# Will this change to a Trainium2 kernel pass its check?

The kernel runs 3 model parts in a row (falcon, hunyuan, whisper) on the 8 cores of one Trainium2 chip. It is written with Tile and Bass and kept as a source tree under src/, which a build step joins into one file. The check builds it, runs it in the instruction-level simulator with the race detector on, and compares the outputs with a reference. The source before the change passes.

## The change

~~~diff
--- a/src/common/arena.py
+++ b/src/common/arena.py
@@ -18,19 +18,19 @@
     at: int
     banks: int = 1
     bufs: int = 1
-def pack(bufs, stages, limit=SBUF_BYTES, tries=2000):
+def pack(bufs, stages, limit=SBUF_BYTES, tries=3000):
     order = {s: i for i, s in enumerate(stages)}
     spans = {b.name: (order[b.first], order[b.last]) for b in bufs}
     sizes = {b.name: -(-b.size // ALIGN) * ALIGN * b.bufs for b in bufs}
+    dice = random.Random(0)
+    weight = {b: sizes[b] * (100 if spans[b] == (0, len(stages) - 1) else 1) for b in sizes}
     best = None
-    for n in range(tries):
-        dice = random.Random(n)
-        weight = {b.name: sizes[b.name] * (1 + (n > 0) * dice.random()) for b in bufs}
-        whole = {b.name: spans[b.name][1] - spans[b.name][0] >= len(stages) - 1 for b in bufs}
-        where = _place(sorted(sizes, key=lambda b: (not whole[b], -weight[b], b)), sizes, spans)
+    for _ in range(tries):
+        tried = {b: w * (1 + (best is not None) * (dice.random() - 0.5)) for b, w in weight.items()}
+        where = _place(sorted(sizes, key=lambda b: (-tried[b], b)), sizes, spans)
         peak = max(where[b] + sizes[b] for b in where)
-        if best is None or peak < best[0]:
-            best = peak, where
+        if best is None or peak <= best[0]:
+            best, weight = (peak, where), tried
         if peak <= limit:
             break
     assert best[0] <= limit, f"arena: needs {best[0]} bytes of {limit}"
--- a/src/common/pipeline.py
+++ b/src/common/pipeline.py
@@ -8,6 +8,7 @@
         self.steps = dict.fromkeys(self.sems, 0)
         self.loads = {}
         self.used = {}
+        self.owed = 0
         self.done, self.last = {}, {}
     def __enter__(self):
         self.critical = self.env.tc.tile_critical(done=self.done)
@@ -36,12 +37,12 @@
             self.env.nc.tensor.wait_ge(self.env.stream.loaded[load.slot], load.count)
     def used_up(self, load, step):
         self.used[load.slot] = step
+        self.env.stream.release(load)
     def refill(self, count=1):
         stream, sync = self.env.stream, self.env.nc.sync
-        for _ in range(count):
-            if not stream.pending:
-                return
-            load = stream.pending.popleft()
+        self.owed += count
+        while self.owed and (load := stream.next_load()):
+            self.owed -= 1
             self.wait(sync, "pe", self.used.get(load.slot, 0))
             for where, src in load.parts:
                 sync.dma_start(out=where(load.view), in_=src).then_inc(stream.loaded[load.slot], 16)
@@ -62,7 +63,8 @@
             for k, (a, b) in enumerate(pairs):
                 mm = nc.tensor.matmul(ps, lhsT=a, rhs=b, start=k == 0, stop=k == len(pairs) - 1)
             at = s.step("pe", mm, load.view, *rhs)
-            s.used_up(load, at)
+            if t % per_load == per_load - 1:
+                s.used_up(load, at)
             s.wait(nc.scalar, "pe", at)
             s.step("act", nc.scalar.activation(out=out(t), in_=ps, func=func, bias=bias(t)), ps, out(t), bias(t))
             s.refill(refills(t))
@@ -81,7 +83,8 @@
                 mm = nc.tensor.matmul(out, lhsT=a, rhs=b, start=t == 0 and not started, stop=t == last_tile)
                 views += [out, a]
             at = s.step("pe", mm, *views)
-            s.used_up(load, at)
+            if t % per_load == per_load - 1:
+                s.used_up(load, at)
             s.refill(refills(t))
         if finish:
             finish(s, at)
--- a/src/common/stream.py
+++ b/src/common/stream.py
@@ -3,37 +3,48 @@
 from src.common.types import BF
 SLOT = 8192
 SLOTS = 8
-def bufs(first, last):
-    return [Buf(f"w.slot{i}", SLOT, first, last) for i in range(SLOTS)]
+MORE = 10
+def bufs(first, last, more_until):
+    return [Buf(f"w.slot{i}", SLOT, first, last if i < SLOTS else more_until) for i in range(MORE)]
 class Load:
-    def __init__(self, stream, number, shape, parts):
-        self.slot = number % SLOTS
-        self.tile = stream.tiles[self.slot]
+    def __init__(self, shape, parts, limit):
+        self.shape, self.parts, self.limit = shape, parts, limit
+        self.slot = self.view = None
+        self.section, self.count = None, 0
+    def take(self, slot, tile):
         count = 1
-        for n in shape[1:]:
+        for n in self.shape[1:]:
             count *= n
-        names = "abcd"[: len(shape) - 1]
-        flat = self.tile[0 : shape[0], 0:count]
-        self.view = flat.rearrange(f"p ({' '.join(names)}) -> p {' '.join(names)}", **dict(zip(names, shape[1:])))
-        self.parts = parts
-        self.section, self.count = None, 0
+        names = "abcd"[: len(self.shape) - 1]
+        flat = tile[0 : self.shape[0], 0:count]
+        self.slot = slot
+        self.view = flat.rearrange(f"p ({' '.join(names)}) -> p {' '.join(names)}", **dict(zip(names, self.shape[1:])))
     def __getitem__(self, index):
         return self.view[index]
 class Stream:
     def __init__(self, env):
         self.env = env
-        self.tiles = [env.tile(f"w.slot{i}", [128, SLOT // 2], BF) for i in range(SLOTS)]
-        self.loaded = [env.tc.alloc_semaphore(f"loaded{i}") for i in range(SLOTS)]
-        self.planned, self.pending = 0, deque()
-    def plan(self, shape, *parts):
+        self.tiles = [env.tile(f"w.slot{i}", [128, SLOT // 2], BF) for i in range(MORE)]
+        self.loaded = [env.tc.alloc_semaphore(f"loaded{i}") for i in range(MORE)]
+        self.free, self.pending = deque(range(MORE)), deque()
+    def plan(self, shape, *parts, slots=SLOTS):
         parts = [p if isinstance(p, tuple) else (lambda view: view, p) for p in parts]
-        load = Load(self, self.planned, shape, parts)
-        self.planned += 1
-        self.pending.append(load)
+        self.pending.append(Load(shape, parts, slots))
+        return self.pending[-1]
+    def next_load(self):
+        slots = [s for s in self.free if self.pending and s < self.pending[0].limit]
+        if not slots:
+            return None
+        load, slot = self.pending.popleft(), slots[0]
+        self.free.remove(slot)
+        load.take(slot, self.tiles[slot])
         return load
+    def release(self, *loads):
+        self.free.extend(load.slot for load in loads)
     def issue(self, count):
         for _ in range(count):
-            load = self.pending.popleft()
+            load = self.next_load()
+            assert load, "stream: no load or no slot"
             for where, src in load.parts:
                 self.fill(where(load.view), src)
     def fill(self, part, src):
--- a/src/falcon/mlp.py
+++ b/src/falcon/mlp.py
@@ -1,13 +1,14 @@
 from src.common.exchange import swap_with_pair
 from src.common.pipeline import contract, expand
+from src.common.stream import MORE, SLOTS
 from src.common.types import ACT, ALU, BF, F32
 from src.falcon import config as C
 PASSES = ((0, 1024, 4), (1024, 512, 8), (1536, 512, 8))
 def plan_loads(env):
     up, down, plan = env.ins["falcon_w_up"], env.ins["falcon_w_down"], env.stream.plan
-    env.kept["f.w_up"] = [plan([128, C.KT, 256], up[:, 256 * m : 256 * m + 256].rearrange("(k p) c -> p k c", p=128)) for m in range(C.FT // 2)]
+    env.kept["f.w_up"] = [plan([128, C.KT, 256], up[:, 256 * m : 256 * m + 256].rearrange("(k p) c -> p k c", p=128), slots=MORE) for m in range(C.FT // 2)]
     env.kept["f.w_down"] = [
-        [plan([128, k, width], down[128 * m : 128 * (m + k), at : at + width].rearrange("(k p) c -> p k c", p=128)) for m in range(0, C.FT, k)]
+        [plan([128, k, width], down[128 * m : 128 * (m + k), at : at + width].rearrange("(k p) c -> p k c", p=128), slots=SLOTS if at else MORE) for m in range(0, C.FT, k)]
         for at, width, k in PASSES
     ]
 def up(env, first, last):
--- a/src/falcon/out.py
+++ b/src/falcon/out.py
@@ -1,11 +1,12 @@
 from src.common.exchange import swap_with_pair
 from src.common.norms import RowStats, center_scale
+from src.common.stream import MORE
 from src.common.transpose import to_columns
 from src.common.types import ALU, BF, F32
 from src.falcon import config as C
 def plan_loads(env):
     w = env.ins["falcon_w_o"].rearrange("(r j p) c -> j p r c", j=2, p=128)
-    env.kept["f.w_o"] = [env.stream.plan([128, 2, C.D], w[j, :, 2 * s : 2 * s + 2, :]) for j in range(2) for s in range(4)]
+    env.kept["f.w_o"] = [env.stream.plan([128, 2, C.D], w[j, :, 2 * s : 2 * s + 2, :], slots=MORE) for j in range(2) for s in range(4)]
 def first_half(env):
     kept = env.kept
     kept["f.o"] = [env.bank(f"f.o{c}", [128, 512], F32) for c in range(4)]
@@ -14,6 +15,7 @@
     for i, group in enumerate(groups):
         for ps, (lhsT, rhs) in zip(kept["f.o"], group):
             env.nc.tensor.matmul(ps[:], lhsT=lhsT, rhs=rhs, start=i == 0, stop=False)
+    env.stream.release(*kept["f.w_o"][:4])
 def run(env):
     nc, kept = env.nc, env.kept
     xo = kept["f.xo"]
@@ -24,6 +26,7 @@
             nc.tensor.matmul(ps[:], lhsT=lhsT, rhs=rhs, start=False, stop=i == 7)
         nc.vector.tensor_tensor(out=x2[:, _side(c)], in0=ps[:], in1=xo[:, _side(c)], op=ALU.add)
         stats.add(c, x2[:, _side(c)])
+    env.stream.release(*kept["f.w_o"][4:])
 def _side(c):
     return slice(512 * c, 512 * c + 512)
 def _heads(env, j, c):
--- a/src/falcon/plan.py
+++ b/src/falcon/plan.py
@@ -1,29 +1,29 @@
 from src.common.arena import Bank, Buf
 from src.falcon import config as C
-STAGES = ["f.norm", "f.qkv", "f.attn", "f.out", "f.norm2", "f.up", "f.down", "f.end"]
+STAGES = ["f.norm", "f.qkv", "f.attn0", "f.attn1", "f.out", "f.norm2", "f.up", "f.down", "f.end"]
 BUFS = [
     Buf("f.vrows", 256, "f.norm", "f.norm"),
     Buf("f.vcols", 512, "f.norm", "f.down"),
-    Buf("f.x", 4096, "f.norm", "f.norm", bufs=4),
-    Buf("f.xn", 4096, "f.norm", "f.norm", bufs=5),
-    *(Buf(f"f.w{n}", C.KT * C.COLS * 2, "f.norm", "f.qkv" if n == "v" else "f.attn") for n in "qkv"),
+    Buf("f.x", 4096, "f.norm", "f.norm", bufs=3),
+    Buf("f.xn", 4096, "f.norm", "f.norm", bufs=4),
+    *(Buf(f"f.w{n}", C.KT * C.COLS * 2, "f.norm", "f.qkv" if n == "v" else "f.attn0") for n in "qkv"),
     Buf("f.ln.stats", 96, "f.norm", "f.norm2", bufs=2),
     Buf("f.ln.mv", 32, "f.norm", "f.norm2", bufs=3),
-    Buf("f.hT", C.KT * C.T * 2, "f.norm", "f.attn"),
-    *(Buf(f"f.{n}{h}", C.T * 2, "f.norm", "f.attn") for n in "qk" for h in range(C.HEADS)),
+    Buf("f.hT", C.KT * C.T * 2, "f.norm", "f.attn0"),
+    *(Buf(f"f.{n}{h}", C.T * 2, "f.norm", "f.attn1") for n in "qk" for h in range(C.HEADS)),
     Buf("f.alibi", 2048, "f.norm", "f.norm"),
-    Buf("f.alibi_part", 3 * 2048, "f.norm", "f.norm"),
+    Buf("f.alibi_part", 3 * 1024, "f.norm", "f.norm"),
     Buf("f.slope", 32, "f.norm", "f.norm", bufs=2),
     Buf("f.iota", 2048, "f.norm", "f.norm"),
-    Buf("f.v", C.TT * C.HEADS * (C.HD + 1) * 2, "f.norm", "f.attn"),
-    *(Buf(f"f.mz{i}", 4 * (C.ROW_MAX + 1) * 2, "f.norm", "f.attn") for i in range(3)),
-    Buf("f.early", 32, "f.attn", "f.attn", bufs=2),
-    Buf("f.p", 8 * 1024, "f.attn", "f.attn", bufs=3),
-    Buf("f.rec", 32, "f.attn", "f.attn", bufs=2),
-    Buf("f.mix", C.TT * 128 * 2, "f.attn", "f.attn", bufs=2),
-    Buf("f.mixT", 2048, "f.attn", "f.out"),
+    Buf("f.v", C.TT * C.HEADS * (C.HD + 1) * 2, "f.norm", "f.attn1"),
+    *(Buf(f"f.mz{i}", 4 * (C.ROW_MAX + 1) * 2, "f.norm", "f.attn1") for i in range(3)),
+    Buf("f.early", 32, "f.attn0", "f.attn1", bufs=2),
+    Buf("f.p", 8 * 1024, "f.attn0", "f.attn1", bufs=3),
+    Buf("f.rec", 32, "f.attn0", "f.attn1", bufs=2),
+    Buf("f.mix", C.TT * 128 * 2, "f.attn0", "f.attn1", bufs=2),
+    Buf("f.mixT", 2048, "f.attn0", "f.out"),
     *(Buf(f"f.mixG{n}", 2048, "f.norm", "f.out") for n in range(2)),
-    Buf("f.xo", 4096, "f.attn", "f.out"),
+    Buf("f.xo", 4096, "f.attn0", "f.out"),
     Buf("f.x2", 8192, "f.out", "h.norm"),
     Buf("f.xn2", 4096, "f.norm2", "f.norm2"),
     Buf("f.h2T", 2 * 4096, "f.out", "f.up"),
--- a/src/falcon/prepare.py
+++ b/src/falcon/prepare.py
@@ -24,17 +24,6 @@
     nc.scalar.dma_start(out=slope[:], in_=env.ins["falcon_slope"].rearrange("(h a) -> h a", a=1))
     slope32 = env.tile("f.slope", [C.HEADS, 1], F32)
     nc.vector.tensor_copy(out=slope32[:], in_=slope[:])
-    part = env.tile("f.alibi_part", [C.HEADS, 3, C.T], BF)
-    for a in range(0, C.T, 512):
-        place = env.tile("f.iota", [C.HEADS, 512], I32)
-        nc.gpsimd.iota(out=place[:], pattern=[[1, 512]], base=a, channel_multiplier=0)
-        term = env.tile("f.alibi", [C.HEADS, 512], F32)
-        nc.gpsimd.tensor_copy(out=term[:], in_=place[:])
-        nc.gpsimd.tensor_scalar(out=term[:], in0=term[:], scalar1=slope32[:, 0:1], scalar2=None, op0=ALU.mult)
-        for i in range(3):
-            nc.gpsimd.tensor_copy(out=part[:, i, a : a + 512], in_=term[:])
-            if i < 2:
-                nc.gpsimd.tensor_tensor(out=term[:], in0=term[:], in1=part[:, i, a : a + 512], op=ALU.subtract)
     q, k = [], []
     for h in range(C.HEADS):
         q.append(env.tile(f"f.q{h}", [128, C.T], BF))
@@ -44,8 +33,19 @@
         nc.gpsimd.memset(q[h][C.ROW_MAX : C.ROW_MAX + 1, :], 0.0)
         nc.gpsimd.memset(k[h][64:128, :], 0.0)
         nc.gpsimd.memset(k[h][C.ROW_MAX : C.ROW_MAX + 1, :], 1.0)
+    for a in range(0, C.T, 512):
+        place = env.tile("f.iota", [C.HEADS, 512], I32)
+        nc.gpsimd.iota(out=place[:], pattern=[[1, 512]], base=a, channel_multiplier=0)
+        term = env.tile("f.alibi", [C.HEADS, 512], F32)
+        nc.gpsimd.tensor_copy(out=term[:], in_=place[:])
+        nc.gpsimd.tensor_scalar(out=term[:], in0=term[:], scalar1=slope32[:, 0:1], scalar2=None, op0=ALU.mult)
+        part = env.tile("f.alibi_part", [C.HEADS, 3, 512], BF)
         for i in range(3):
-            nc.scalar.dma_start(out=k[h][C.ROW_BIAS + i : C.ROW_BIAS + i + 1, :], in_=part[h : h + 1, i, :])
+            nc.gpsimd.tensor_copy(out=part[:, i, :], in_=term[:])
+            if i < 2:
+                nc.gpsimd.tensor_tensor(out=term[:], in0=term[:], in1=part[:, i, :], op=ALU.subtract)
+        for h in range(C.HEADS):
+            nc.scalar.dma_start(out=k[h][C.ROW_BIAS : C.AUG, a : a + 512], in_=part[h : h + 1, :, :])
     v = env.tile("f.v", [128, C.TT, C.HEADS, C.HD + 1], BF)
     nc.gpsimd.memset(v[:, :, :, C.HD : C.HD + 1], 1.0)
     env.kept |= {"f.q": q, "f.k": k, "f.v": v, "f.mz": MaxColumns(env, "f.mz", [128, 4, C.ROW_MAX + 1], 3)}
--- a/src/hunyuan/mem.py
+++ b/src/hunyuan/mem.py
@@ -1,11 +1,12 @@
 from src.common.exchange import all_gather
 from src.common.headnorm import head_rms
+from src.common.stream import MORE
 from src.common.transpose import leave, to_columns
 from src.common.types import BF, F32
 from src.hunyuan import config as C
 def plan_loads(env):
     split = lambda n: env.ins[f"hunyuan_w_{n}"].rearrange("(k p) c -> p k c", p=128)
-    env.kept["h.w_ckv"] = env.stream.plan([128, 2, C.MK, C.COLS], *((lambda view, i=i: view[:, i, :, :], split(n)) for i, n in enumerate(("ck", "cv"))))
+    env.kept["h.w_ckv"] = env.stream.plan([128, 2, C.MK, C.COLS], *((lambda view, i=i: view[:, i, :, :], split(n)) for i, n in enumerate(("ck", "cv"))), slots=MORE)
 def load(env):
     mem = env.kept["h.mem"] = env.tile("h.mem", [128, 2, C.MD], BF)
     env.stream.fill(mem[:], env.ins["hunyuan_mem"].rearrange("(t p) d -> p t d", p=128))
@@ -37,6 +38,7 @@
             nc.tensor.matmul(out, lhsT=memT[:, k, 128 * t : 128 * t + 128], rhs=w[:, :, k, :], start=False, stop=k == C.MK - 1)
         leave(env, cv[:, t, :, 0 : C.HD], ps[:, 1, :, :], on_act=True)
         normed.append(head_rms(env, "h.rms", ps[:, 0, :, :], C.EPS))
+    env.stream.release(w)
     yield
     for h in range(C.MINE):
         to_columns(env, "h.ctr", ck[0 : C.HD, h, :], [k_[:, h, :] for k_ in normed], scale=kept["h.gain"][:, 1:2])
--- a/src/hunyuan/out.py
+++ b/src/hunyuan/out.py
@@ -42,6 +42,7 @@
         for out, (lhsT, rhs) in zip(ps, group):
             nc.tensor.matmul(out[:], lhsT=lhsT, rhs=rhs, start=i == 0, stop=i == len(groups) - 1)
         if i and i % C.MINE == 0:
+            env.stream.release(w[i // C.MINE - 1])
             env.stream.issue(1)
     for out, c in zip(ps, C.CHUNKS):
         nc.vector.tensor_tensor(out=x1[:, c], in0=out[:], in1=kept["h.m2"][:, c], op=ALU.mult)
@@ -67,18 +68,24 @@
             nc.tensor.transpose(out=pt[:, h, :], in_=q[:, h, :], identity=env.consts.ident[: C.N, : C.N])
         leave(env, cq[0 : C.HD, 4 * g : 4 * g + 4, :], pt[:], on_act=True)
     one_behind((lambda g=g: project(g), lambda q, g=g: turn(q, g)) for g in range(4))
+    env.stream.release(*kept["h.w_cq"])
 def cross_out(env):
     nc, kept = env.nc, env.kept
     mixT = env.tile("h.cmixT", [128, C.KT, C.N], BF)
     _transposed(env, kept["h.cmix"], mixT)
     x2 = kept["h.x2"] = env.tile("h.x2", [C.N, C.D], F32)
     stats = kept["h.stats"] = RowStats(env, "h.ln", C.N, len(C.CHUNKS))
-    for i, c in enumerate(C.CHUNKS):
-        ps = env.bank("h.cops", [C.N, c.stop - c.start], F32)
-        pairs = [env.rows.pair("h.co", C.N, c)]
-        pairs += [(mixT[:, k + j, :], kept["h.w_co"][k // 2][:, j, c]) for k, n in SLOTS for j in range(n)]
-        accumulate(env, ps[:], pairs)
-        nc.vector.tensor_tensor(out=x2[:, c], in0=ps[:], in1=kept["h.x1"][:, c], op=ALU.add)
+    ps = [env.bank(f"h.o{i}", [C.N, c.stop - c.start], F32) for i, c in enumerate(C.CHUNKS)]
+    groups = [(None, [env.rows.pair("h.co", C.N, c) for c in C.CHUNKS])]
+    groups += [(kept["h.w_co"][k // 2] if j == n - 1 else None, [(mixT[:, k + j, :], kept["h.w_co"][k // 2][:, j, c]) for c in C.CHUNKS]) for k, n in SLOTS for j in range(n)]
+    for i, (used_up, group) in enumerate(groups):
+        for out, (lhsT, rhs) in zip(ps, group):
+            nc.tensor.matmul(out[:], lhsT=lhsT, rhs=rhs, start=i == 0, stop=i == len(groups) - 1)
+        if used_up:
+            env.stream.release(used_up)
+            env.stream.issue(1)
+    for i, (out, c) in enumerate(zip(ps, C.CHUNKS)):
+        nc.vector.tensor_tensor(out=x2[:, c], in0=out[:], in1=kept["h.x1"][:, c], op=ALU.add)
         stats.add(i, x2[:, c])
 def norm2(env):
     h2T = env.tile("h.h2T", [128, 2, C.KT, C.N], BF)
--- a/src/hunyuan/plan.py
+++ b/src/hunyuan/plan.py
@@ -6,7 +6,7 @@
     Buf("h.vcols", 256, "f.qkv", "h.up"),
     Buf("h.gain", 32, "f.qkv", "h.qkv"),
     Buf("h.silu", 64, "f.norm2", "f.norm2", bufs=3),
-    Buf("h.wmod", 2 * C.KT * C.MOD, "f.attn", "f.norm2"),
+    Buf("h.wmod", 2 * C.KT * C.MOD, "f.attn1", "f.norm2"),
     Buf("h.bmod", 2112, "f.norm2", "f.norm2"),
     Buf("h.modrow", 4224, "f.norm2", "f.up"),
     Buf("h.modrows", 512, "f.up", "f.down"),
@@ -76,7 +76,6 @@
     Bank("h.crow", 0, banks=2),
     Bank("h.cC", 2, banks=2, bufs=2),
     Bank("h.cpv", 0, bufs=2),
-    Bank("h.cops", 2, bufs=2),
     Bank("h.up", 0, bufs=4),
     Bank("h.dn", 0, banks=2, bufs=2),
 ]
--- a/src/hunyuan/qkv.py
+++ b/src/hunyuan/qkv.py
@@ -27,6 +27,7 @@
     env.kept |= {"h.q": q, "h.k": k, "h.v": v, "h.mz": MaxColumns(env, "h.mz", [128, 3, C.AUG], 3)}
 def run(env):
     one_behind((lambda r=r: _multiply(env, r), lambda normed, r=r: _turn(env, r, normed)) for r in range(8))
+    env.stream.release(env.kept["h.w_qk"], env.kept["h.w_v"])
 def _multiply(env, r):
     nc, kept = env.nc, env.kept
     hG, qk, wv = kept["h.hG"], kept["h.w_qk"], kept["h.w_v"]
--- a/src/schedule.py
+++ b/src/schedule.py
@@ -33,7 +33,7 @@
 STAGES = [*f_plan.STAGES, *h_plan.STAGES, *w_plan.STAGES]
 def buffers():
     first, last = STAGES[0], STAGES[-1]
-    shared = [*consts.bufs(first, last), *biasrows.bufs(first, last), *stream.bufs(first, last)]
+    shared = [*consts.bufs(first, last), *biasrows.bufs(first, last), *stream.bufs(first, last, "f.down")]
     return [*shared, *f_plan.BUFS, *h_plan.BUFS, *w_plan.BUFS]
 def arena(tc, stack):
     return Arena(tc, stack, buffers(), [*f_plan.BANKS, *h_plan.BANKS, *w_plan.BANKS], STAGES)
@@ -66,13 +66,13 @@
     f_prepare.rows(env)
     h_prepare.run(env)
     w_prepare.run(env)
-    env.stream.issue(8)
-    h_mod.load(env)
+    env.stream.issue(10)
     f_qkv.queries_keys(env, 0, 512, 512)
     f_qkv.values(env, range(4, 8))
     f_attn.pair(env, 0)
     f_qkv.queries_keys(env, 1, 0, 512)
     f_qkv.queries_keys(env, 1, 512, 512)
+    h_mod.load(env)
     f_attn.pair(env, 1)
     h_mem.load(env)
     w_mem.load(env)
@@ -139,11 +139,8 @@
         h_cross.run(env, filler)
         run_all(filler)
         h_out.cross_out(env)
-        env.stream.issue(3)
         run_all(w_mem.piece(env, 5))
         h_out.norm2(env)
-        with behind_loads(env, env.kept["h.h2T"][:, 1, :, :]):
-            env.stream.issue(3)
         w_attn.operands(env)
         h_mlp.up(env)
         w_attn.load_self(env)
~~~

## Review

The change makes the slot of a weight load dynamic, through a free list, and re-packs the arena. What does the schedule in src/schedule.py issue and run, stage by stage?

~~~text
$ cat -n src/schedule.py | sed -n '30,109p'
30	from src.whisper import out as w_out
31	from src.whisper import plan as w_plan
32	from src.whisper import prepare as w_prepare
33	STAGES = [*f_plan.STAGES, *h_plan.STAGES, *w_plan.STAGES]
34	def buffers():
35	    first, last = STAGES[0], STAGES[-1]
36	    shared = [*consts.bufs(first, last), *biasrows.bufs(first, last), *stream.bufs(first, last)]
37	    return [*shared, *f_plan.BUFS, *h_plan.BUFS, *w_plan.BUFS]
38	def arena(tc, stack):
39	    return Arena(tc, stack, buffers(), [*f_plan.BANKS, *h_plan.BANKS, *w_plan.BANKS], STAGES)
40	def _plan_loads(env):
41	    f_out.plan_loads(env)
42	    h_mem.plan_loads(env)
43	    f_mlp.plan_loads(env)
44	    h_qkv.plan_loads(env)
45	    h_out.plan_loads(env)
46	    h_mlp.plan_loads(env)
47	def run(env):
48	    consts.build(env)
49	    env.stream = Stream(env)
50	    env.rows = BiasRows(env)
51	    _plan_loads(env)
52	    f_norm.load(env, [0, 1])
53	    f_prepare.run(env)
54	    f_qkv.load(env, "q")
55	    f_norm.load(env, [2, 3])
56	    f_qkv.load(env, "k")
57	    f_qkv.load(env, "v")
58	    f_norm.run(env, [0, 1])
59	    f_norm.run(env, [2, 3])
60	    f_norm.load(env, [4, 5, 6, 7])
61	    f_prepare.score_operands(env)
62	    f_qkv.queries_keys(env, 0, 0, 256)
63	    f_qkv.queries_keys(env, 0, 256, 256)
64	    f_qkv.values(env, range(0, 4))
65	    f_norm.run(env, [4, 5, 6, 7])
66	    f_prepare.rows(env)
67	    h_prepare.run(env)
68	    w_prepare.run(env)
69	    env.stream.issue(8)
70	    h_mod.load(env)
71	    f_qkv.queries_keys(env, 0, 512, 512)
72	    f_qkv.values(env, range(4, 8))
73	    f_attn.pair(env, 0)
74	    f_qkv.queries_keys(env, 1, 0, 512)
75	    f_qkv.queries_keys(env, 1, 512, 512)
76	    f_attn.pair(env, 1)
77	    h_mem.load(env)
78	    w_mem.load(env)
79	    w_mem.begin(env)
80	    with pe_order(env):
81	        f_out.first_half(env)
82	        env.stream.issue(4)
83	        h_mem.turn(env)
84	        f_out.run(env)
85	        mod = h_mod.run(env)
86	        next(mod)
87	        weave(f_out.norm(env), mod)
88	        run_all(mod)
89	        with behind_loads(env, env.kept["f.h2T"][:, 1, :, :]):
90	            env.stream.issue(4)
91	        h_mod.share(env)
92	        mem = h_mem.run(env)
93	        next(mem)
94	        env.stream.issue(1)
95	        f_mlp.up(env, 0, 4)
96	        run_all(mem)
97	        f_mlp.up(env, 4, 32)
98	        h_mod.fetch(env)
99	        f_mlp.down(env, 0)
100	        for i in (0, 1, 2):
101	            w_mem.fetch(env, i)
102	        h_qkv.operands(env)
103	        h_norm.begin(env)
104	        f_mlp.finish(env, 0)
105	        h_norm.add(env, 0)
106	        h_norm.add(env, 1)
107	        f_mlp.down(env, 1)
108	        f_mlp.down(env, 2, 0, 24, refill=False)
109	        h_mod.columns(env)
~~~

Lines 69 to 97 of src/schedule.py issue 8 loads before the change, which the diff makes 10, then 4, 4 and 1. What follows up to the end, so that each issue can be counted?

~~~text
$ cat -n src/schedule.py | sed -n '109,170p'
109	        h_mod.columns(env)
110	        f_mlp.finish(env, 1)
111	        h_norm.add(env, 2)
112	        h_norm.run(env)
113	        f_mlp.down(env, 2, 24, 32, refill=False)
114	        f_mlp.finish(env, 2)
115	        for i in (0, 1):
116	            run_all(w_mem.piece(env, i))
117	            w_mem.fetch(env, i + 3)
118	        with behind_sends(env, env.kept["h.hG"]):
119	            f_finish.run(env)
120	        with behind_loads(env, env.kept["h.hG"]):
121	            env.stream.issue(4)
122	        h_qkv.run(env)
123	        env.stream.issue(2)
124	        with behind_loads(env, env.kept["h.q"][0]):
125	            f_finish.store(env)
126	        h_mod.gates(env)
127	        h_cross.operands(env)
128	        filler = w_mem.piece(env, 2, on_act=False)
129	        h_attn.run(env, filler)
130	        run_all(filler)
131	        w_mem.fetch(env, 5)
132	        h_out.run(env)
133	        filler = w_mem.piece(env, 3)
134	        run_all(filler)
135	        h_out.turn(env)
136	        h_out.cross_q(env)
137	        env.stream.issue(6)
138	        filler = w_mem.piece(env, 4, on_act=False)
139	        h_cross.run(env, filler)
140	        run_all(filler)
141	        h_out.cross_out(env)
142	        env.stream.issue(3)
143	        run_all(w_mem.piece(env, 5))
144	        h_out.norm2(env)
145	        with behind_loads(env, env.kept["h.h2T"][:, 1, :, :]):
146	            env.stream.issue(3)
147	        w_attn.operands(env)
148	        h_mlp.up(env)
149	        w_attn.load_self(env)
150	        w_out.load(env)
151	        w_attn.load_cross(env)
152	        w_mlp.load(env)
153	    with pe_order(env, DVE_):
154	        for i in range(3):
155	            h_mlp.down(env, i)
156	            w_layer.take(env, i)
157	        w_layer.begin(env)
158	    w_layer.run(env)
~~~

The earlier lines of src/schedule.py gave the order as far as h_mod.columns at line 109. How does src/common/pipeline.py wait, refill and record the use of slots before the change?

~~~text
$ cat -n src/common/pipeline.py | sed -n '1,80p'
1	from src.common.types import ACT
2	class Section:
3	    def __init__(self, env):
4	        self.env = env
5	        if "sems" not in env.kept:
6	            env.kept["sems"] = {e: env.tc.alloc_semaphore(f"{e}_steps") for e in ("pe", "act", "dve")}
7	        self.sems = env.kept["sems"]
8	        self.steps = dict.fromkeys(self.sems, 0)
9	        self.loads = {}
10	        self.used = {}
11	        self.done, self.last = {}, {}
12	    def __enter__(self):
13	        self.critical = self.env.tc.tile_critical(done=self.done)
14	        self.critical.__enter__()
15	        return self
16	    def __exit__(self, *error):
17	        if error[0] is None:
18	            for tile, at in self.last.values():
19	                for sem, count in at.items():
20	                    self.done.setdefault((sem, count), []).append(tile)
21	        return self.critical.__exit__(*error)
22	    def touch(self, sem, count, *views):
23	        for view in views:
24	            tile = view.tensor.ap()
25	            self.last.setdefault(view.tensor.name, (tile, {}))[1][sem] = count
26	    def step(self, engine, instruction, *views):
27	        instruction.then_inc(self.sems[engine], 1)
28	        self.steps[engine] += 1
29	        self.touch(self.sems[engine], self.steps[engine], *views)
30	        return self.steps[engine]
31	    def wait(self, engine, other, step):
32	        if step > 0:
33	            engine.wait_ge(self.sems[other], step)
34	    def ready(self, load):
35	        if load.section is self:
36	            self.env.nc.tensor.wait_ge(self.env.stream.loaded[load.slot], load.count)
37	    def used_up(self, load, step):
38	        self.used[load.slot] = step
39	    def refill(self, count=1):
40	        stream, sync = self.env.stream, self.env.nc.sync
41	        for _ in range(count):
42	            if not stream.pending:
43	                return
44	            load = stream.pending.popleft()
45	            self.wait(sync, "pe", self.used.get(load.slot, 0))
46	            for where, src in load.parts:
47	                sync.dma_start(out=where(load.view), in_=src).then_inc(stream.loaded[load.slot], 16)
48	                self.loads[load.slot] = self.loads.get(load.slot, 0) + 16
49	            load.section, load.count = self, self.loads[load.slot]
50	            self.touch(stream.loaded[load.slot], load.count, load.view)
51	def expand(env, loads, banks, tiles, per_load, lhsT, rhs, out, func, bias, refills):
52	    nc = env.nc
53	    with Section(env) as s:
54	        for t in tiles:
55	            load = loads[t // per_load]
56	            if t % per_load == 0:
57	                s.ready(load)
58	            n = t - tiles[0]
59	            ps = banks[n % len(banks)]
60	            s.wait(nc.tensor, "act", n - len(banks) + 1)
61	            pairs = [(lhsT(load, t, k), r) for k, r in enumerate(rhs)]
62	            for k, (a, b) in enumerate(pairs):
63	                mm = nc.tensor.matmul(ps, lhsT=a, rhs=b, start=k == 0, stop=k == len(pairs) - 1)
64	            at = s.step("pe", mm, load.view, *rhs)
65	            s.used_up(load, at)
66	            s.wait(nc.scalar, "pe", at)
67	            s.step("act", nc.scalar.activation(out=out(t), in_=ps, func=func, bias=bias(t)), ps, out(t), bias(t))
68	            s.refill(refills(t))
69	def contract(env, loads, per_load, tiles, last_tile, begin, sums, refills, finish=None):
70	    nc = env.nc
71	    with Section(env) as s:
72	        for out, a, b in begin:
73	            nc.tensor.matmul(out, lhsT=a, rhs=b, start=True, stop=False)
74	            s.touch(s.sems["pe"], 1, out, a, b)
75	        for n, t in enumerate(tiles):
76	            load = loads[t // per_load]
77	            if n == 0 or t % per_load == 0:
78	                s.ready(load)
79	            views = [load.view]
80	            for out, a, b, started in sums(load, t):
~~~

Line 64 and line 65 of src/common/pipeline.py mark a slot used at each tile's step, and refill waits on that step. Which refill counts does each falcon section pass, and with which per_load?

~~~text
$ cat -n src/falcon/mlp.py | sed -n '1,70p'
1	from src.common.exchange import swap_with_pair
2	from src.common.pipeline import contract, expand
3	from src.common.types import ACT, ALU, BF, F32
4	from src.falcon import config as C
5	PASSES = ((0, 1024, 4), (1024, 512, 8), (1536, 512, 8))
6	def plan_loads(env):
7	    up, down, plan = env.ins["falcon_w_up"], env.ins["falcon_w_down"], env.stream.plan
8	    env.kept["f.w_up"] = [plan([128, C.KT, 256], up[:, 256 * m : 256 * m + 256].rearrange("(k p) c -> p k c", p=128)) for m in range(C.FT // 2)]
9	    env.kept["f.w_down"] = [
10	        [plan([128, k, width], down[128 * m : 128 * (m + k), at : at + width].rearrange("(k p) c -> p k c", p=128)) for m in range(0, C.FT, k)]
11	        for at, width, k in PASSES
12	    ]
13	def up(env, first, last):
14	    kept = env.kept
15	    h2T, cols = kept["f.h2T"], kept["f.cols"]
16	    if first == 0:
17	        kept["f.hid"] = env.tile("f.hid", [128, C.FT, 2, 128], BF)
18	    hid = kept["f.hid"]
19	    banks = [env.bank("f.up", [128, 2, 128], F32)[:] for _ in range(4)]
20	    expand(
21	        env, kept["f.w_up"], banks, range(first, last), 2,
22	        lhsT=lambda load, t, k: load[:, k, 128 * (t % 2) : 128 * (t % 2) + 128],
23	        rhs=[h2T[:, :, k, :] for k in range(C.KT)],
24	        out=lambda t: hid[:, t, :, :],
25	        func=ACT.Gelu_apprx_tanh,
26	        bias=lambda t: cols["b_up"][:, t : t + 1],
27	        refills=lambda t: t % 2,
28	    )
29	def down(env, n, first=0, last=C.FT, refill=True):
30	    nc, kept = env.nc, env.kept
31	    hid, x2 = kept["f.hid"], kept["f.x2"]
32	    at, width, k = PASSES[n]
33	    cuts = [slice(a, a + 512) for a in range(0, width, 512)]
34	    if first == 0:
35	        kept["f.dn"] = env.bank(f"f.dn{n}", [128, 2, width], F32)
36	    ps = kept["f.dn"]
37	    begin = [(ps[:, 1, c], *env.rows.pair("f.down", 128, slice(at + c.start, at + c.stop))) for c in cuts] if first == 0 else []
38	    def sums(load, t):
39	        return [(ps[:, who, c], hid[:, t, 1 - who, :], load[:, t % k, c], who == 1) for who in range(2) for c in cuts]
40	    def empty(s, step):
41	        part = kept["f.part"] = env.tile(f"f.part{n}", [128, width], BF)
42	        s.wait(nc.scalar, "pe", step)
43	        s.step("act", nc.scalar.copy(out=part[:], in_=ps[:, 0, :]), part, ps)
44	        side = x2[:, at : at + width]
45	        s.wait(nc.vector, "pe", step)
46	        s.step("dve", nc.vector.tensor_tensor(out=side, in0=ps[:, 1, :], in1=side, op=ALU.add), side, ps)
47	    contract(env, kept["f.w_down"][n], k, range(first, last), C.FT - 1, begin, sums, lambda t: int(refill and t % k == k - 1), empty if last == C.FT else None)
48	    if last == C.FT:
49	        got = kept[f"f.got{n}"] = env.tile(f"f.got{n}", [128, width], BF)
50	        swap_with_pair(env, got[:], kept["f.part"][:])
51	def finish(env, n):
52	    kept = env.kept
53	    at, width, _ = PASSES[n]
54	    side = slice(at, at + width)
55	    if n == 0:
56	        kept["f.y0"] = env.tile("f.y0", [128, C.D], BF)
57	    env.nc.vector.tensor_tensor(out=kept["f.y0"][:, side], in0=kept["f.x2"][:, side], in1=kept[f"f.got{n}"][:], op=ALU.add)
~~~

The hazards to decide include: arena size and overlap, slots beyond the first eight living only until f.down, free-list counts, and stale waits in refill. The change shows parts of src/hunyuan/out.py but not the planned loads. Which loads does it plan, and which blocks does it consume and refill?

~~~text
$ cat -n src/hunyuan/out.py | sed -n '1,80p'
1	from src.common.exchange import swap_with_pair
2	from src.common.headnorm import head_rms
3	from src.common.matmul import accumulate
4	from src.common.norms import RowStats
5	from src.common.order import one_behind
6	from src.common.transpose import leave
7	from src.common.types import ALU, BF, F32
8	from src.hunyuan import config as C
9	from src.hunyuan.norm import shifted
10	QUAD = 4 * C.HD
11	SLOTS = [(k, min(2, C.KT - k)) for k in range(0, C.KT, 2)]
12	def plan_loads(env):
13	    kept, plan, w = env.kept, env.stream.plan, env.ins["hunyuan_w_o"]
14	    kept["h.w_o"] = []
15	    for r in range(8):
16	        parts = []
17	        for h in range(C.MINE):
18	            first = C.HD * (C.MINE * r + h)
19	            rows = min(128, C.D - first)
20	            parts.append((lambda view, h=h, rows=rows: view[0:rows, h, :], w[first : first + rows, :]))
21	            if rows < 128:
22	                parts.append((lambda view, h=h, rows=rows: view[rows:128, h, :], w[0 : 128 - rows, :]))
23	        kept["h.w_o"].append(plan([128, C.MINE, C.D], *parts))
24	    for name in ("cq", "co"):
25	        w = env.ins[f"hunyuan_w_{name}"]
26	        kept[f"h.w_{name}"] = [plan([128, n, C.D], w[128 * k : 128 * (k + n), :].rearrange("(j p) c -> p j c", p=128)) for k, n in SLOTS]
27	def _transposed(env, x, out, blocks=range(C.KT)):
28	    for k in blocks:
29	        ps = env.bank("h.tr", [128, C.N], BF)
30	        env.nc.tensor.transpose(out=ps[:], in_=x[:, 128 * k : 128 * k + 128], identity=env.consts.ident[: C.N, : C.N])
31	        leave(env, out[:, k, :], ps[:], on_act=k % 2)
32	def run(env):
33	    nc, kept = env.nc, env.kept
34	    mixG, w = kept["h.mixG"], kept["h.w_o"]
35	    x1 = kept["h.x1"] = env.tile("h.x1", [C.N, C.D], F32)
36	    x1b = kept["h.x1b"] = env.tile("h.x1b", [C.N, C.D], BF)
37	    x1T = kept["h.x1T"] = env.tile("h.x1T", [128, C.KT, C.N], BF)
38	    ps = [env.bank(f"h.o{i}", [C.N, c.stop - c.start], F32) for i, c in enumerate(C.CHUNKS)]
39	    groups = [[env.rows.pair("h.o", C.N, c) for c in C.CHUNKS]]
40	    groups += [[(mixG[:, r, h, :], w[r][:, h, c]) for c in C.CHUNKS] for r in range(8) for h in range(C.MINE)]
41	    for i, group in enumerate(groups):
42	        for out, (lhsT, rhs) in zip(ps, group):
43	            nc.tensor.matmul(out[:], lhsT=lhsT, rhs=rhs, start=i == 0, stop=i == len(groups) - 1)
44	        if i and i % C.MINE == 0:
45	            env.stream.issue(1)
46	    for out, c in zip(ps, C.CHUNKS):
47	        nc.vector.tensor_tensor(out=x1[:, c], in0=out[:], in1=kept["h.m2"][:, c], op=ALU.mult)
48	        nc.vector.tensor_tensor(out=x1[:, c], in0=x1[:, c], in1=kept["f.y0"][0 : C.N, c], op=ALU.add)
49	        nc.scalar.copy(out=x1b[:, c], in_=x1[:, c])
50	def turn(env):
51	    for c in C.CHUNKS:
52	        _transposed(env, env.kept["h.x1b"], env.kept["h.x1T"], range(c.start // 128, c.stop // 128))
53	def cross_q(env):
54	    nc, kept = env.nc, env.kept
55	    x1T = kept["h.x1T"]
56	    cq = kept["h.cq"]
57	    def project(g):
58	        side = slice(QUAD * g, QUAD * g + QUAD)
59	        ps = env.bank("h.cqps", [C.N, 4, C.HD], F32)
60	        pairs = [env.rows.pair("h.cq", C.N, side)]
61	        pairs += [(x1T[:, k + j, :], kept["h.w_cq"][k // 2][:, j, side]) for k, n in SLOTS for j in range(n)]
62	        accumulate(env, ps[:].rearrange("p h d -> p (h d)"), pairs)
63	        return head_rms(env, "h.rms2", ps[:], C.EPS)
64	    def turn(q, g):
65	        pt = env.bank("h.cqT", [C.HD, 4, C.N], BF)
66	        for h in range(4):
67	            nc.tensor.transpose(out=pt[:, h, :], in_=q[:, h, :], identity=env.consts.ident[: C.N, : C.N])
68	        leave(env, cq[0 : C.HD, 4 * g : 4 * g + 4, :], pt[:], on_act=True)
69	    one_behind((lambda g=g: project(g), lambda q, g=g: turn(q, g)) for g in range(4))
70	def cross_out(env):
71	    nc, kept = env.nc, env.kept
72	    mixT = env.tile("h.cmixT", [128, C.KT, C.N], BF)
73	    _transposed(env, kept["h.cmix"], mixT)
74	    x2 = kept["h.x2"] = env.tile("h.x2", [C.N, C.D], F32)
75	    stats = kept["h.stats"] = RowStats(env, "h.ln", C.N, len(C.CHUNKS))
76	    for i, c in enumerate(C.CHUNKS):
77	        ps = env.bank("h.cops", [C.N, c.stop - c.start], F32)
78	        pairs = [env.rows.pair("h.co", C.N, c)]
79	        pairs += [(mixT[:, k + j, :], kept["h.w_co"][k // 2][:, j, c]) for k, n in SLOTS for j in range(n)]
80	        accumulate(env, ps[:], pairs)
~~~

The placement order of the arena is changed too. How does src/common/arena.py place buffers and banks, and what does a tile's offset depend on?

~~~text
$ cat -n src/common/arena.py | sed -n '1,80p'
1	import math
2	import random
3	from dataclasses import dataclass
4	import concourse.bass as bass
5	ALIGN = 32
6	BANK = 2048
7	SBUF_BYTES = 212_800
8	@dataclass(frozen=True)
9	class Buf:
10	    name: str
11	    size: int
12	    first: str
13	    last: str
14	    bufs: int = 1
15	@dataclass(frozen=True)
16	class Bank:
17	    name: str
18	    at: int
19	    banks: int = 1
20	    bufs: int = 1
21	def pack(bufs, stages, limit=SBUF_BYTES, tries=2000):
22	    order = {s: i for i, s in enumerate(stages)}
23	    spans = {b.name: (order[b.first], order[b.last]) for b in bufs}
24	    sizes = {b.name: -(-b.size // ALIGN) * ALIGN * b.bufs for b in bufs}
25	    best = None
26	    for n in range(tries):
27	        dice = random.Random(n)
28	        weight = {b.name: sizes[b.name] * (1 + (n > 0) * dice.random()) for b in bufs}
29	        whole = {b.name: spans[b.name][1] - spans[b.name][0] >= len(stages) - 1 for b in bufs}
30	        where = _place(sorted(sizes, key=lambda b: (not whole[b], -weight[b], b)), sizes, spans)
31	        peak = max(where[b] + sizes[b] for b in where)
32	        if best is None or peak < best[0]:
33	            best = peak, where
34	        if peak <= limit:
35	            break
36	    assert best[0] <= limit, f"arena: needs {best[0]} bytes of {limit}"
37	    return best[1]
38	def _place(names, sizes, spans):
39	    placed, where = [], {}
40	    for name in names:
41	        (lo, hi), size, at = spans[name], sizes[name], 0
42	        for start, end, first, last in sorted(placed):
43	            if first <= hi and lo <= last and start < at + size and at < end:
44	                at = end
45	        placed.append((at, at + size, lo, hi))
46	        where[name] = at
47	    return where
48	class Arena:
49	    def __init__(self, tc, stack, bufs, banks, stages):
50	        self.bufs = {b.name: b for b in bufs}
51	        self.banks = {b.name: b for b in banks}
52	        assert len(self.bufs) == len(bufs) and len(self.banks) == len(banks), "arena: a name is used twice"
53	        self.where = pack(bufs, stages)
54	        self.sbuf = stack.enter_context(tc.tile_pool(name="arena", bufs=1))
55	        self.psum = stack.enter_context(tc.tile_pool(name="banks", bufs=1, space=bass.MemoryType.PSUM))
56	    def tile(self, name, shape, dtype):
57	        b = self.bufs[name]
58	        size = -(-b.size // ALIGN) * ALIGN
59	        return _view(self.sbuf, name, shape, dtype, size, b.bufs, self.where[name])
60	    def bank(self, name, shape, dtype):
61	        b = self.banks[name]
62	        return _view(self.psum, name, shape, dtype, b.banks * BANK, b.bufs, b.at * BANK)
63	def _view(pool, name, shape, dtype, size, bufs, offset):
64	    count = math.prod(shape[1:])
65	    assert count * dtype_size(dtype) <= size, f"arena: {name} {shape} does not fit {size} bytes"
66	    label = name.replace(".", "_")
67	    flat = pool.tile([128, size // dtype_size(dtype)], dtype, name=label, tag=label, bufs=bufs, offset=offset)
68	    names = "abcd"[: len(shape) - 1]
69	    spread = f"p ({' '.join(names)}) -> p {' '.join(names)}"
70	    return flat[0 : shape[0], 0:count].rearrange(spread, **dict(zip(names, shape[1:])))
71	def dtype_size(dtype):
72	    return 2 if "bfloat16" in str(dtype) else 4
~~~

The hunyuan bank h.cops is removed and h.o0 onward is reused. Which banks does src/hunyuan/plan.py give them?

~~~text
$ cat -n src/hunyuan/plan.py | sed -n '1,80p'
1	from src.common.arena import Bank, Buf
2	from src.hunyuan import config as C
3	STAGES = ["h.norm", "h.qkv", "h.attn", "h.out", "h.cq", "h.cross", "h.co", "h.norm2", "h.up", "h.down", "h.end"]
4	BUFS = [
5	    Buf("h.vrows", 256, "f.qkv", "f.qkv"),
6	    Buf("h.vcols", 256, "f.qkv", "h.up"),
7	    Buf("h.gain", 32, "f.qkv", "h.qkv"),
8	    Buf("h.silu", 64, "f.norm2", "f.norm2", bufs=3),
9	    Buf("h.wmod", 2 * C.KT * C.MOD, "f.attn", "f.norm2"),
10	    Buf("h.bmod", 2112, "f.norm2", "f.norm2"),
11	    Buf("h.modrow", 4224, "f.norm2", "f.up"),
12	    Buf("h.modrows", 512, "f.up", "f.down"),
13	    Buf("h.modcols", 192, "f.up", "h.norm2"),
14	    Buf("h.m2", 4 * C.D, "h.attn", "h.out"),
15	    Buf("h.m5", 4 * C.D, "h.attn", "h.end"),
16	    Buf("h.mem", 4096, "f.out", "f.out"),
17	    Buf("h.memT", 4096, "f.out", "f.norm2"),
18	    Buf("h.ck", 1024, "f.norm2", "f.up"),
19	    Buf("h.cv", 712, "f.norm2", "f.up"),
20	    Buf("h.ckG", 8192, "f.out", "h.cross"),
21	    Buf("h.cvG", 8 * 712, "f.out", "h.cross"),
22	    Buf("h.rms.sq", 1408, "f.norm2", "h.qkv", bufs=2),
23	    Buf("h.rms.ss", 64, "f.norm2", "h.qkv", bufs=3),
24	    Buf("h.rms.out", 704, "f.norm2", "h.qkv", bufs=2),
25	    Buf("h.rms2.sq", C.D, "h.cq", "h.cq", bufs=2),
26	    Buf("h.rms2.ss", 32, "h.cq", "h.cq", bufs=2),
27	    Buf("h.rms2.out", C.D // 2, "h.cq", "h.cq", bufs=2),
28	    Buf("h.ln.stats", 96, "f.down", "h.norm2", bufs=2),
29	    Buf("h.ln.mv", 32, "f.down", "h.norm2", bufs=2),
30	    Buf("h.xn", 2 * C.D, "h.norm", "h.norm2"),
31	    Buf("h.hT", C.KT * C.N * 2, "h.norm", "h.norm"),
32	    Buf("h.hG", 8 * C.KT * C.N * 2, "f.norm2", "h.qkv"),
33	    *(Buf(f"h.{n}{h}", C.T * 2, "h.norm", "h.co" if (n, h) == ("q", 0) else "h.attn") for n in "qk" for h in range(C.MINE)),
34	    Buf("h.v", 8 * C.MINE * (C.HD + 1) * 2, "h.norm", "h.attn"),
35	    *(Buf(f"h.mz{i}", 3 * C.AUG * 2, "h.norm", "h.attn") for i in range(3)),
36	    Buf("h.p", 8 * C.T, "h.attn", "h.attn", bufs=3),
37	    Buf("h.rec", 32, "h.attn", "h.cross", bufs=2),
38	    Buf("h.mix", C.QT * C.HD * 2, "h.attn", "h.attn", bufs=2),
39	    Buf("h.mixT", 8 * C.MINE * C.N * 2, "h.norm", "h.out"),
40	    Buf("h.mixG", 8 * C.MINE * C.N * 2, "h.norm", "h.out"),
41	    Buf("h.x1", 4 * C.D, "h.out", "h.co"),
42	    Buf("h.x1b", 2 * C.D, "h.out", "h.cq"),
43	    Buf("h.x1T", C.KT * C.N * 2, "h.out", "h.cq"),
44	    Buf("h.cq", C.HEADS * C.N * 2, "h.attn", "h.cross"),
45	    Buf("h.cmz0", C.HEADS * C.AUG * 2, "h.attn", "h.cross"),
46	    Buf("h.cp", 8 * C.N * 2, "h.cross", "h.cross", bufs=4),
47	    Buf("h.cmix", 2 * C.D, "h.cross", "h.co"),
48	    Buf("h.cmixT", C.KT * C.N * 2, "h.co", "h.co"),
49	    Buf("h.x2", 4 * C.D, "h.co", "h.end"),
50	    Buf("h.h2T", 2 * C.KT * C.N * 2, "h.out", "h.up"),
51	    Buf("h.hid", C.FT * 2 * C.N * 2, "h.up", "h.down"),
52	    Buf("h.part", 1024, "h.down", "h.end", bufs=2),
53	    *(Buf(f"h.got{i}", 1024, "h.norm2", "h.end") for i in range(3)),
54	    Buf("h.ff", 2048, "h.down", "h.end", bufs=2),
55	    *(Buf(f"h.y1{i}", 1024, "h.down", "w.cross") for i in range(3)),
56	]
57	BANKS = [
58	    Bank("h.vps", 0),
59	    Bank("h.mod", 4, bufs=2),
60	    Bank("h.mtr", 6, bufs=2),
61	    Bank("h.ckv", 6, bufs=2),
62	    Bank("h.ctr", 6, bufs=2),
63	    Bank("h.tr", 0, bufs=2),
64	    Bank("h.qk", 2, bufs=2),
65	    Bank("h.vv", 4, bufs=2),
66	    Bank("h.qkT", 0, bufs=2),
67	    Bank("h.sA", 4, banks=2),
68	    Bank("h.sC", 2, bufs=2),
69	    Bank("h.pv", 0),
70	    Bank("h.row", 1),
71	    Bank("h.mt", 1),
72	    *(Bank(f"h.o{i}", 2 + i) for i in range(3)),
73	    Bank("h.cqps", 2, bufs=2),
74	    Bank("h.cqT", 4, bufs=2),
75	    Bank("h.cA", 2, banks=2, bufs=2),
76	    Bank("h.crow", 0, banks=2),
77	    Bank("h.cC", 2, banks=2, bufs=2),
78	    Bank("h.cpv", 0, bufs=2),
79	    Bank("h.cops", 2, bufs=2),
80	    Bank("h.up", 0, bufs=4),
~~~

The lines of src/hunyuan/plan.py give h.q and h.k a first stage of h.norm, yet src/schedule.py line 102 calls h_qkv.operands between two passes of f.down. How do the docs describe tiles given an explicit offset, their release and the waits against an older tile in the same bytes?

~~~text
$ grep -rnE 'offset|releas|tile_critical' docs
(library or docs, not printed)
~~~

The grep in docs pointed to lines 46 to 90 of docs/trainium-docs/programming-models/02-tile.md. What does the page say a tile over older bytes waits for?

~~~text
$ cat -n docs/trainium-docs/programming-models/02-tile.md | sed -n '44,90p'
(library or docs, not printed)
~~~

By the page's section on offsets, when an SBUF or PSUM tile is placed with offset=, Tile holds back its first write until every tile previously written in the same bytes has been used for the last time. The free list needs h.w_ckv released before the next issue. In src/hunyuan/mem.py, where does the release of h.w_ckv fall against its yields?

~~~text
$ cat -n src/hunyuan/mem.py | sed -n '9,60p'
9	def load(env):
10	    mem = env.kept["h.mem"] = env.tile("h.mem", [128, 2, C.MD], BF)
11	    env.stream.fill(mem[:], env.ins["hunyuan_mem"].rearrange("(t p) d -> p t d", p=128))
12	def turn(env):
13	    nc = env.nc
14	    mem = env.kept.pop("h.mem")
15	    memT = env.kept["h.memT"] = env.tile("h.memT", [128, C.MK, C.MEM], BF)
16	    for k in range(0, C.MK, 4):
17	        ps = env.bank("h.mtr", [128, 4, C.MEM], BF)
18	        for i in range(4):
19	            for t in range(2):
20	                nc.tensor.transpose(out=ps[:, i, 128 * t : 128 * t + 128], in_=mem[:, t, 128 * (k + i) : 128 * (k + i) + 128], identity=env.consts.ident[:])
21	        leave(env, memT[:, k : k + 4, :], ps[:], on_act=True)
22	def run(env):
23	    nc, kept = env.nc, env.kept
24	    w, memT = kept["h.w_ckv"], kept["h.memT"]
25	    ck = env.tile("h.ck", [128, C.MINE, C.MEM], BF)
26	    nc.gpsimd.memset(ck[64:128], 0.0)
27	    nc.gpsimd.memset(ck[C.ROW_MAX : C.AUG], 1.0)
28	    cv = env.tile("h.cv", [128, 2, C.MINE, C.HD + 1], BF)
29	    nc.gpsimd.memset(cv[:, :, :, C.HD : C.HD + 1], 1.0)
30	    normed = []
31	    for t in range(2):
32	        ps = env.bank("h.ckv", [128, 2, C.MINE, C.HD], F32)
33	        out = ps[:].rearrange("p i h d -> p (i h d)")
34	        bias, row = env.rows.pair("h.ckv", 128, slice(0, 2 * C.COLS))
35	        nc.tensor.matmul(out, lhsT=bias, rhs=row, start=True, stop=False)
36	        for k in range(C.MK):
37	            nc.tensor.matmul(out, lhsT=memT[:, k, 128 * t : 128 * t + 128], rhs=w[:, :, k, :], start=False, stop=k == C.MK - 1)
38	        leave(env, cv[:, t, :, 0 : C.HD], ps[:, 1, :, :], on_act=True)
39	        normed.append(head_rms(env, "h.rms", ps[:, 0, :, :], C.EPS))
40	    yield
41	    for h in range(C.MINE):
42	        to_columns(env, "h.ctr", ck[0 : C.HD, h, :], [k_[:, h, :] for k_ in normed], scale=kept["h.gain"][:, 1:2])
43	    ckG = env.tile("h.ckG", [128, 8, C.MINE, C.MEM], BF)
44	    cvG = env.tile("h.cvG", [128, 8, 2, C.MINE * (C.HD + 1)], BF)
45	    all_gather(env, ckG[:].rearrange("p r h k -> p r (h k)"), ck[:].rearrange("p h k -> p (h k)"), "R p f -> S p R f")
46	    all_gather(env, cvG[:].rearrange("p r t c -> p r (t c)"), cv[:].rearrange("p t h c -> p (t h c)"), "R p f -> S p R f")
47	    kept |= {"h.ckG": ckG, "h.cvG": cvG}
~~~

In mem.py the release at h.w_ckv comes before the first yield, so slot 8 is free before src/schedule.py line 94. With f.x down to 3 slots and f.xn down to 4, how do load and run in src/falcon/norm.py hold those tiles?

~~~text
$ cat -n src/falcon/norm.py | sed -n '1,70p'
1	from src.common.norms import center_scale, mean_rstd
2	from src.common.transpose import to_columns
3	from src.common.types import BF
4	from src.falcon import config as C
5	def load(env, tiles):
6	    for t in tiles:
7	        x = env.tile("f.x", [128, C.D], BF)
8	        env.nc.sync.dma_start(out=x[:], in_=env.ins["falcon_x"][128 * t : 128 * t + 128, :])
9	        env.kept[f"f.x{t}"] = x
10	def run(env, tiles):
11	    if "f.hT" not in env.kept:
12	        env.kept["f.hT"] = env.tile("f.hT", [128, C.KT, C.T], BF)
13	    hT, cols = env.kept["f.hT"], env.kept["f.cols"]
14	    block = []
15	    for t in tiles:
16	        x = env.kept.pop(f"f.x{t}")
17	        mv = mean_rstd(env, "f.ln", x[:], 128, C.D, C.EPS)
18	        xn = env.tile("f.xn", [128, C.D], BF)
19	        center_scale(env, xn[:], x[:], mv, 128)
20	        block.append(xn)
21	    side = slice(128 * tiles[0], 128 * tiles[-1] + 128)
22	    for k in range(C.KT):
23	        to_columns(env, "f.tr", hT[:, k, side], [n[:, 128 * k : 128 * k + 128] for n in block],
24	                   cols["g_a"][:, k : k + 1], cols["b_a"][:, k : k + 1], on_act=k % 4 != 0)
~~~

In src/falcon/norm.py each x is last used by its own center_scale, and run over 4 to 7 holds exactly four xn, so three and four slots rotate without a cycle in those lines. How does src/common/exchange.py order the peers' writes into a tile that lies on older bytes?

~~~text
$ cat -n src/common/exchange.py | sed -n '1,70p'
1	import itertools
2	import concourse.bass as bass
3	from concourse.replica_groups import get_cc_xor_peer_info
4	from concourse.libnrt import get_dma_mask_from_physical, logical_to_physical_core_id
5	from src.common.types import CORES, SP_
6	_COUNT = itertools.count()
7	def all_gather(env, dst, src, repeat, sizes=None):
8	    _broadcast(env, dst, src, repeat=repeat, sizes=sizes)
9	def all_to_all(env, dst, src, rearrange, sizes=None):
10	    _broadcast(env, dst, src, rearrange=rearrange, sizes=sizes)
11	def _broadcast(env, dst, src, **how):
12	    nc, tc = env.nc, env.tc
13	    arrived, sent = _semaphores(tc)
14	    done = {}
15	    with tc.tile_critical(done=done):
16	        send = nc.gpsimd.remote_dma_broadcast_einops(dst, src, remote_sem=arrived, local_sem=sent, **how)
17	        done |= {(arrived, send.ins.remote_sem_inc()): [_whole(dst)], (sent, nc.gpsimd.remote_dma_broadcast_local_sem_inc): [_whole(src)]}
18	def swap_with_pair(env, dst, src):
19	    nc, tc = env.nc, env.tc
20	    arrived, sent = _semaphores(tc)
21	    with tc.tile_critical(done={(arrived, 16): [_whole(dst)], (sent, 16): [_whole(src)]}):
22	        for arm in nc.gpsimd.switch_core_id(n=128):
23	            to = get_cc_xor_peer_info(arm.logical, 1)
24	            nc.gpsimd.remote_dma(dst, src, remote_sem=arrived, local_sem=sent, pid=to.peer_pid, routing_id=to.peer_routing_id, dma_engine_mask=to.peer_dma_mask)
25	def _whole(ap):
26	    return ap.tensor.ap()
27	def _semaphores(tc):
28	    count = next(_COUNT)
29	    return tc.alloc_semaphore(f"arrived{count}"), tc.alloc_semaphore(f"sent{count}")
30	def to_rank0(env, whole, pieces):
31	    nc, tc = env.nc, env.tc
32	    arrived, sent = _semaphores(tc)
33	    count = len(pieces(0))
34	    src = _whole(pieces(0)[0][1])
35	    done = {(sent, 16 * count): [src]}
36	    with tc.tile_critical(done=done):
37	        for arm in nc.gpsimd.switch_core_id(n=128):
38	            rank = arm.logical % CORES
39	            pid, rid, mask = _route(arm, 0)
40	            for dst, piece in pieces(rank):
41	                nc.gpsimd.remote_dma(dst, piece, remote_sem=arrived, local_sem=sent, pid=pid, routing_id=rid, dma_engine_mask=mask)
42	            _add(nc, sent, (16 - _bits(mask)) * count)
43	            total = sum(_bits(_route_mask(arm, r)) for r in range(CORES)) * count
44	            if rank:
45	                _add(nc, arrived, total)
46	        done[(arrived, total)] = [_whole(whole)]
47	def from_rank0(env, dst, src):
48	    nc, tc = env.nc, env.tc
49	    arrived, sent = _semaphores(tc)
50	    with tc.tile_critical(done={(arrived, 2): [_whole(dst)], (sent, 16): [_whole(src)]}):
51	        for arm in nc.gpsimd.switch_core_id(n=128):
52	            if arm.logical % CORES:
53	                _add(nc, sent, 16)
54	                continue
55	            free, sends = 0xFFFF, []
56	            routes = sorted((_route(arm, r) for r in range(CORES)), key=lambda route: _bits(route[2]))
57	            for pid, rid, mask in routes:
58	                engines = [b for b in range(16) if mask & free & (1 << b)][:2]
59	                mine = sum(1 << b for b in engines)
60	                free &= ~mine
61	                sends.append(bass.RemoteDMATransfer(dma_engine_mask=mine, src=bass.Src(src), dst=bass.Dst(dst, rid=rid, pnc=pid, write_sem=arrived)))
62	            nc.gpsimd.remote_dma_fused(sends, local_sem=sent)
63	def _add(nc, sem, n):
64	    if n:
65	        nc.gpsimd.sem_inc(sem, n)
66	def store_on_rank0(env, pairs):
67	    for arm in env.tc.SwitchCoreId([SP_], n=128):
68	        if arm.logical % CORES == 0:
69	            for out, whole in pairs:
70	                env.nc.sync.dma_start(out=out, in_=whole)
~~~

The exchange.py sends ask no permission of the receiver. The shape of the alibi DMA stays open. The fit of the pack search stays open too. Does the check on the changed kernel pass?

## Verdict

1. The change takes load slots from a free list, adds slots 8 and 9 until f.down, splits f.attn, shrinks f.x and f.xn, and moves refills into cross_out.
2. Slots: before, number % 8 fixed the slot. Now issues of 10, 4, 4 and 1 (schedule.py 69 to 94) meet 10 slots, then 4 and 4 releases in out.py and 1 in mem.py before its yield. The later issues of 4, 2, 8 and 6, and those in cross_out, also meet slots below 8 already released.
3. Refill: the slot taken was released in the same section, so line 45 of pipeline.py waits on its last step. In down pass 0 the slots 8 and 9 are skipped by the limit once the loads of later passes are next, so two of its eight refills stay owed and are dropped with the section.
4. Reuse of bytes: by 02-tile.md line 48, Tile holds back the first write of a tile placed with offset= until the tiles written earlier on its bytes have had their last use. In exchange.py the peers' writes ask no permission. Their senders and the dataflow were not all read, so this is likely closed, not proven.
5. f.x and f.xn: norm.py frees each x after its own center_scale and holds four xn at most, so no slot cycle shows.
6. cross_out: h.o0 to h.o2 take banks 2 to 4, where Tile likely adds the waits.
7. Open: whether the pack search finds 212800 bytes, and whether the DMA from 1 by 3 by 512 into 3 by 512 is accepted. Capacity weighs most; it likely fits. The kernel likely passes.

Forecast: passes.

## The check

~~~text
tile_stack_falcon_hunyuan_whisper.py: 46 modules, 2117 lines
Relative error of output 0 in the simulator: 4.730e-03
Relative error of output 1 in the simulator: 5.083e-03
Relative error of output 2 in the simulator: 6.662e-03
1 passed
~~~

## What the pass rests on

The check passed, so the pack fits and the alibi DMA is accepted. The change hands out a slot at trace time, when its last matmul is only written down. Does the wait of refill in src/common/pipeline.py carry the order between that matmul and the new DMA?

In refill the sync engine waits for the PE step recorded by used_up before it writes the next weights into the slot taken from the free list. The release only moves a number at trace time and orders nothing on the chip, and the code in the critical section sets its own semaphore waits. Without this wait the sync engine should start the DMA while PE still reads the old weights, or before PE has reached them, so the race detector should report a write against matmul reads of a w.slot tile in f.up.

~~~diff
--- a/src/common/pipeline.py
+++ b/src/common/pipeline.py
@@ -43,7 +43,6 @@
         self.owed += count
         while self.owed and (load := stream.next_load()):
             self.owed -= 1
-            self.wait(sync, "pe", self.used.get(load.slot, 0))
             for where, src in load.parts:
                 sync.dma_start(out=where(load.view), in_=src).then_inc(stream.loaded[load.slot], 16)
                 self.loads[load.slot] = self.loads.get(load.slot, 0) + 16
~~~

The result should be a data race: a RaceCondition between a sync DMA write and a PE matmul read of a w.slot tile, likely in the first section of f_mlp.up. The build itself should succeed.

~~~text
tile_stack_falcon_hunyuan_whisper.py: 46 modules, 2116 lines
E   concourse.bass_interp.WorkerRaceCondition: Worker process crashed during simulation: 1 (exit code 1), 2 (exit code 1), 3 (exit code 1), 4 (exit code 1), 5 (exit code 1), 6 (exit code 1), 7 (exit code 1), 8 (exit code 1)
E   Worker 1 raised bass_rust.RaceCondition: Single-core race (core 0)
E   WRITE(w_slot9_129) without proper synchronization with prior op READ(w_slot9_129) which is PE instruction #1845, but this WRITE is only synchronized with PE instructions through #1808. The current op is SDMA packets on HWDGE queue of SP (qSPDynamicHW) engines 0,1,2,3,4,5,6,7,8,9,10,11,12,13,14,15 (#69 on engine 0).
E   Prior Instruction I-2139 :  PE Matmult wait:S[Activation_88]>=128 out=[dt.float32@f_up_2133_set:[[512, 128], [1, 256]]] in=[dt.bfloat16@f_h2T_1737_set:[[4096, 128], [2048, 2], [1, 128]], dt.bfloat16@w_slot9_129_set:[[4096, 128], [1, 128]]] start_tensor_calc=True stop_tensor_calc=False tile_size=(128, 128) tile_position=(0, 0)  layer=timed_kernel
E   Current Instruction I-2175 :  SP DMACopy out=[dt.bfloat16@w_slot9_129_set:[[4096, 128], [256, 16], [1, 256]]] in=[dt.bfloat16@falcon_w_up_set+2560:[[4096, 128], [524288, 16], [1, 256]]] queue=qSPDynamicHW mode=Copy oob_is_err=True cce_op=AluOpType.bypass single_packet=False ant_dge_precooked=True  update:S[loaded9]+=16 layer=timed_kernel
E   Prior READ AP: PhysicalAccessPattern(ap=[[4096, 128], [1, 128]], offset=0, dtype=dt.bfloat16, dynamic_ap_info=None, memref='w_slot9_129', memsetref='w_slot9_129_set', shape_register=None, bass_ap=None)
E   Current WRITE AP: PhysicalAccessPattern(ap=[[4096, 128], [256, 16], [1, 256]], offset=0, dtype=dt.bfloat16, dynamic_ap_info=None, memref='w_slot9_129', memsetref='w_slot9_129_set', shape_register=None, bass_ap=None)
E   Shadow view of prior READ:1175
E   Shadow view of current WRITE:800
E   Prior Instruction Traceback:
E     File "test_sim_stack_falcon_hunyuan_whisper.py", line 1161, in test_tile_stack_falcon_hunyuan_whisper
E       _rtest()
E     File "test_sim_stack_falcon_hunyuan_whisper.py", line 867, in test_tile_stack_falcon_hunyuan_whisper
E       _ret = tile_stack_falcon_hunyuan_whisper_kernel(tc, ins, outs)
E     File "src/main.py:12, in tile_stack_falcon_hunyuan_whisper_kernel
E       schedule__run(env)
E     File "src/schedule.py:95, in schedule__run
E       falcon_mlp__up(env, 0, 4)
E     File "src/falcon/mlp.py:21, in falcon_mlp__up
E       common_pipeline__expand(
E     File "src/common/pipeline.py:63, in common_pipeline__expand
E       mm = nc.tensor.matmul(ps, lhsT=a, rhs=b, start=k == 0, stop=k == len(pairs) - 1)
E   Current Instruction Traceback:
E     File "test_sim_stack_falcon_hunyuan_whisper.py", line 1161, in test_tile_stack_falcon_hunyuan_whisper
E       _rtest()
E     File "test_sim_stack_falcon_hunyuan_whisper.py", line 867, in test_tile_stack_falcon_hunyuan_whisper
E       _ret = tile_stack_falcon_hunyuan_whisper_kernel(tc, ins, outs)
E     File "src/main.py:12, in tile_stack_falcon_hunyuan_whisper_kernel
E       schedule__run(env)
E     File "src/schedule.py:95, in schedule__run
E       falcon_mlp__up(env, 0, 4)
E     File "src/falcon/mlp.py:21, in falcon_mlp__up
E       common_pipeline__expand(
E     File "src/common/pipeline.py:69, in common_pipeline__expand
E       s.refill(refills(t))
E     File "src/common/pipeline.py:47, in refill
E       sync.dma_start(out=where(load.view), in_=src).then_inc(stream.loaded[load.slot], 16)
E   caused by RuntimeError: in instruction I-2175: OpDebugInfo(OpDebugInfoData { op_name: None, tensorizer_id: None, filename: Some("tile_stack_falcon_hunyuan_whisper.py"), lineno: Some(557), bass_funcname: Some("common_pipeline__Section.refill"), kernel_name: Some("test_tile_stack_falcon_hunyuan_whisper:timed_kernel"), 
E   (The other workers' errors are in this exception's `raised`, and on stderr.)
1 failed
~~~

## Why

In src/common/pipeline.py, Section.used_up records a PE step for a slot and, after the change, also returns the slot to the free list of src/common/stream.py. That list only chooses a slot while the kernel is traced; in refill, the sync engine's wait on the recorded PE step orders the new DMA after the matmuls. With that wait removed, worker 1 reported a RaceCondition: the refill DMA wrote w_slot9 without proper synchronization with a PE matmul read, in f_mlp.up(env, 0, 4). The runs do not isolate the release at a load's last tile, the issues outside sections, the limit on slots 8 and 9, the packing or the split stages. In these runs, refills that waited for the PE step recorded for their slot held, and a refill without that wait, into w_slot9 in f_mlp.up(env, 0, 4), raced.

Read before the verdict: src/schedule.py:30-109, src/schedule.py:109-170, src/common/pipeline.py:1-80, src/falcon/mlp.py:1-70, src/hunyuan/out.py:1-80, src/common/arena.py:1-80, src/hunyuan/plan.py:1-80, docs/trainium-docs/programming-models/02-tile.md:44-90, src/hunyuan/mem.py:9-60, src/falcon/norm.py:1-70, src/common/exchange.py:1-70.
